# Will this change to a Trainium2 kernel pass its check?

The kernel runs 3 model parts in a row (granite350, mixerl, yuan) on the 8 cores of one Trainium2 chip. It is written with Tile and Bass and kept as a source tree under src/, which a build step joins into one file. The check builds it, runs it in the instruction-level simulator with the race detector on, and compares the outputs with a reference. The source before the change passes.

## The change

~~~diff
--- a/src/common/arena.py
+++ b/src/common/arena.py
@@ -6,7 +6,7 @@
 }
 GRANITE_W = {"g_wo": ((8, 128), BF), "g_wgu": ((8, 512), BF), "g_wd": ((2, 1024), BF)}
 MIXER_W = {"m_wtu": ((3, 512), BF), "m_wtd": ((4, 384), BF), "m_wup": ((8, 512), BF), "m_wdn": ((4, 1024), BF), "m_row": ((3, 128), BF), "m_vec": ((3, 128), BF)}
-YUAN_W = {"y_w": ((8, 1376), BF), "y_wd": ((6, 2048), BF), "y_stage": ((3, 1376), BF), "y_fold": ((2, 344), F32), "y_dg": ((2, 128), BF)}
+YUAN_W = {"y_w": ((8, 1376), BF), "y_wd": ((6, 2048), BF), "y_stage": ((3, 1376), BF), "y_fold": ((2, 344), F32)}
 KEPT = {
     "m_bs": ((3, 6), F32), "m_bg": ((3, 8, 6), F32), "g_yall0": ((8, 3, 128), BF), "g_yall1": ((8, 2, 128), BF), "g_yall2": ((8, 3, 128), BF), "m_yall": ((8, 3, 128), BF),
     "g_y": ((8, 128), BF), "m_y": ((3, 128), BF), "g_part": ((3, 1024), BF), "g_parts": ((3, 8, 128), BF),
--- a/src/order.py
+++ b/src/order.py
@@ -1,36 +1,35 @@
 ORDER = [
     ("consts",), ("turn", 0, 0), ("squares", 0), ("scales", 0), ("prepare",), ("turn", 1, 1), ("project", 0), ("squares", 1), ("turn", 2, 0),
     ("scales", 1), ("squares", 2), ("project", 1), ("rotate", 0), ("scales", 2), ("project", 2), ("rotate", 1), ("split", 0), ("rotate", 2),
-    ("others",), ("split", 1), ("peak", 0, 0), ("diag", 0), ("split", 2), ("row", 0), ("peak", 1, 0), ("turn", 3, 1), ("score", 0, 0), ("row", 1),
-    ("peak", 2, 0), ("peak", 2, 1), ("value", 0, 0), ("squares", 3), ("score", 1, 0), ("norm", 0), ("row", 2), ("mix", 0), ("scales", 3),
-    ("value", 1, 0), ("norm", 1), ("mvec",), ("send", 0), ("score", 2, 0), ("score", 2, 1), ("mix", 1), ("value", 2, 0), ("value", 2, 1), ("send", 1),
-    ("norm", 2), ("mix", 2), ("send", 2), ("project", 3), ("rotate", 3), ("turn", 4, 0), ("squares", 4), ("split", 3), ("scales", 4), ("resid", 0),
-    ("project", 4), ("squares", 5), ("rturn", 0), ("resid", 1), ("scales", 5), ("resid", 2), ("rturn", 1), ("turn", 5, 1), ("rotate", 4),
-    ("rturn", 2), ("peak", 3, 0), ("peak", 3, 1), ("project", 5), ("gate", 0), ("gscale", 0), ("rotate", 5), ("split", 4), ("gate", 1), ("gscale", 1),
-    ("hid", 0), ("hturn", 0), ("gscale", 2), ("gate", 2), ("hid", 1), ("down", 0), ("squares", 6), ("hid", 2), ("scales", 6), ("hturn", 1),
-    ("dsend", 0), ("turn", 6, 0), ("down", 1), ("hturn", 2), ("project", 6), ("dsend", 1), ("down", 2), ("split", 5), ("rotate", 6), ("split", 6),
-    ("dsend", 2), ("turn", 7, 1), ("add", 0), ("squares", 7), ("add", 1), ("row", 3), ("peak", 4, 0), ("peak", 4, 1), ("peak", 4, 2), ("scales", 7),
-    ("score", 3, 0), ("score", 3, 1), ("project", 7), ("rotate", 7), ("value", 3, 0), ("value", 3, 1), ("norm", 3), ("fold", 0, 0, 0), ("add", 2),
-    ("split", 7), ("mix", 3), ("mstat", 0), ("mstat", 1), ("mstat", 2), ("peak", 4, 3), ("fold", 0, 1, 1), ("mprep", 0), ("mprep", 1), ("row", 4),
-    ("peak", 5, 0), ("peak", 5, 1), ("send", 3), ("peak", 5, 2), ("home", 0), ("score", 4, 0), ("score", 4, 1), ("score", 4, 2), ("peak", 5, 3),
-    ("value", 4, 0), ("mcenter", 0), ("value", 4, 1), ("mcenter", 1), ("value", 4, 2), ("row", 5), ("mscale", 0), ("mcenter", 2), ("score", 5, 0),
-    ("score", 5, 1), ("score", 5, 2), ("mup", 0), ("value", 5, 0), ("mscale", 1), ("mscale", 2), ("norm", 4), ("value", 5, 1), ("mup", 1),
-    ("peak", 6, 0), ("mup", 2), ("peak", 6, 1), ("mix", 4), ("value", 5, 2), ("norm", 5), ("peak", 6, 2), ("mdn",), ("mix", 5), ("peak", 6, 3),
-    ("mprep", 2), ("mprep", 3), ("mout",), ("resid", 3), ("row", 6), ("send", 4), ("send", 5), ("peak", 7, 0), ("peak", 7, 1), ("rturn", 3),
-    ("peak", 7, 2), ("score", 6, 0), ("score", 6, 1), ("score", 6, 2), ("peak", 7, 3), ("value", 6, 0), ("score", 6, 3), ("value", 6, 1),
-    ("value", 6, 2), ("mbias",), ("row", 7), ("value", 6, 3), ("norm", 6), ("fold", 1, 0, 0), ("mix", 6), ("score", 7, 0), ("mdev",), ("score", 7, 1),
-    ("score", 7, 2), ("value", 7, 0), ("mcup", 0), ("fold", 1, 1, 0), ("mcup", 1), ("fold", 2, 0, 0), ("mrow",), ("send", 6), ("mcup", 2),
-    ("gscale", 3), ("fold", 2, 1, 0), ("mcor", 0), ("diag", 3), ("mcor", 1), ("mcup", 3), ("fold", 3, 0, 1), ("mcor", 2), ("value", 7, 1),
-    ("mcor", 3), ("value", 7, 2), ("gate", 3), ("mcdn", 0), ("mcdn", 1), ("mcdn", 2), ("fold", 3, 1, 1), ("score", 7, 3), ("fold", 4, 0, 0),
-    ("value", 7, 3), ("fold", 4, 1, 0), ("diag", 5), ("madd", 0), ("fold", 5, 0, 0), ("madd", 1), ("norm", 7), ("mhand", 0), ("hid", 3), ("mhand", 1),
-    ("resid", 4), ("resid", 5), ("show", 0), ("hturn", 3), ("rturn", 4), ("resid", 6), ("rturn", 5), ("down", 3), ("dsend", 3), ("fold", 5, 1, 1),
-    ("mix", 7), ("madd", 2), ("diag", 6), ("fold", 6, 0, 0), ("fold", 6, 1, 1), ("diag", 7), ("yscale",), ("fold", 7, 0, 1), ("fold", 7, 1, 1),
-    ("ygate", 0), ("send", 7), ("gscale", 4), ("gate", 4), ("gscale", 5), ("hid", 4), ("add", 3), ("gate", 5), ("hid", 5), ("hturn", 4), ("rturn", 6),
-    ("yrow",), ("ygate", 1), ("yact", 0), ("yact", 1), ("yhid", 0), ("down", 4), ("hturn", 5), ("dsend", 4), ("resid", 7), ("down", 5), ("ygate", 2),
-    ("dsend", 5), ("yact", 2), ("yhid", 1), ("ygate", 3), ("yact", 3), ("yhid", 2), ("ygate", 4), ("gscale", 6), ("yact", 4), ("yhid", 3),
-    ("gate", 6), ("hid", 6), ("rturn", 7), ("ygate", 5), ("yact", 5), ("yhid", 4), ("add", 4), ("add", 5), ("hturn", 6), ("home", 1), ("yhid", 5),
-    ("ydn", 0, 0), ("down", 6), ("dsend", 6), ("ydn", 0, 1), ("gscale", 7), ("gate", 7), ("hid", 7), ("ydn", 1, 0), ("hturn", 7), ("ydn", 1, 1),
-    ("add", 6), ("down", 7), ("show", 1), ("dsend", 7), ("yadd", 0, 0), ("yadd", 0, 1), ("yhome", 0, 0), ("yhome", 0, 1), ("yadd", 1, 0),
-    ("yhome", 1, 0), ("yadd", 1, 1), ("yhome", 1, 1), ("add", 7), ("home", 2), ("show", 2), ("show", 3), ("show", 4),
+    ("others",), ("split", 1), ("peak", 0, 0), ("split", 2), ("row", 0), ("peak", 1, 0), ("turn", 3, 1), ("score", 0, 0), ("row", 1), ("peak", 2, 0),
+    ("peak", 2, 1), ("value", 0, 0), ("squares", 3), ("score", 1, 0), ("norm", 0), ("row", 2), ("mix", 0), ("scales", 3), ("value", 1, 0),
+    ("norm", 1), ("mvec",), ("send", 0), ("score", 2, 0), ("score", 2, 1), ("mix", 1), ("value", 2, 0), ("value", 2, 1), ("send", 1), ("norm", 2),
+    ("mix", 2), ("send", 2), ("project", 3), ("rotate", 3), ("turn", 4, 0), ("squares", 4), ("resid", 0), ("scales", 4), ("rturn", 0), ("resid", 1),
+    ("resid", 2), ("rturn", 1), ("rturn", 2), ("project", 4), ("split", 3), ("turn", 5, 1), ("rotate", 4), ("gate", 0), ("gscale", 0), ("split", 4),
+    ("gate", 1), ("gscale", 1), ("gscale", 2), ("hid", 0), ("squares", 5), ("hturn", 0), ("gate", 2), ("scales", 5), ("hid", 1), ("hid", 2),
+    ("project", 5), ("rotate", 5), ("peak", 3, 0), ("peak", 3, 1), ("split", 5), ("row", 3), ("peak", 4, 0), ("peak", 4, 1), ("peak", 4, 2),
+    ("down", 0), ("squares", 6), ("hturn", 1), ("dsend", 0), ("turn", 6, 0), ("peak", 4, 3), ("turn", 7, 1), ("down", 1), ("scales", 6), ("hturn", 2),
+    ("squares", 7), ("dsend", 1), ("down", 2), ("project", 6), ("dsend", 2), ("score", 3, 0), ("score", 3, 1), ("rotate", 6), ("scales", 7),
+    ("add", 0), ("split", 6), ("project", 7), ("value", 3, 0), ("rotate", 7), ("value", 3, 1), ("row", 4), ("norm", 3), ("peak", 5, 0), ("add", 1),
+    ("split", 7), ("add", 2), ("mix", 3), ("score", 4, 0), ("score", 4, 1), ("mstat", 0), ("mstat", 1), ("mstat", 2), ("peak", 5, 1), ("score", 4, 2),
+    ("peak", 5, 2), ("value", 4, 0), ("peak", 5, 3), ("send", 3), ("home", 0), ("value", 4, 1), ("value", 4, 2), ("norm", 4), ("row", 5),
+    ("peak", 6, 0), ("mix", 4), ("peak", 6, 1), ("score", 5, 0), ("send", 4), ("score", 5, 1), ("score", 5, 2), ("peak", 6, 2), ("value", 5, 0),
+    ("peak", 6, 3), ("value", 5, 1), ("value", 5, 2), ("mcenter", 0), ("row", 6), ("mcenter", 1), ("mscale", 0), ("mcenter", 2), ("score", 6, 0),
+    ("score", 6, 1), ("score", 6, 2), ("mup", 0), ("value", 6, 0), ("mscale", 1), ("score", 6, 3), ("mup", 1), ("mscale", 2), ("value", 6, 1),
+    ("norm", 5), ("mup", 2), ("value", 6, 2), ("mix", 5), ("value", 6, 3), ("norm", 6), ("peak", 7, 0), ("peak", 7, 1), ("mdn",), ("mix", 6),
+    ("peak", 7, 2), ("peak", 7, 3), ("mout",), ("send", 5), ("resid", 3), ("resid", 4), ("row", 7), ("rturn", 3), ("mprep", 0), ("score", 7, 0),
+    ("mbias",), ("score", 7, 1), ("score", 7, 2), ("value", 7, 0), ("score", 7, 3), ("value", 7, 1), ("mprep", 1), ("value", 7, 2), ("value", 7, 3),
+    ("norm", 7), ("mcup", 0), ("mdev",), ("mcup", 1), ("mrow",), ("mcup", 2), ("mcor", 0), ("mcor", 1), ("send", 6), ("mcup", 3), ("gscale", 3),
+    ("mix", 7), ("mprep", 2), ("mcor", 2), ("gate", 3), ("fold", 0, 0), ("fold", 0, 1), ("hid", 3), ("rturn", 4), ("mprep", 3), ("fold", 1, 0),
+    ("hturn", 3), ("mcor", 3), ("down", 3), ("fold", 1, 1), ("mcdn", 0), ("mcdn", 1), ("mcdn", 2), ("fold", 2, 0), ("gate", 4), ("send", 7),
+    ("fold", 2, 1), ("madd", 0), ("fold", 3, 0), ("mhand", 0), ("fold", 3, 1), ("madd", 1), ("fold", 4, 0), ("mhand", 1), ("gscale", 4), ("resid", 5),
+    ("dsend", 3), ("hid", 4), ("resid", 6), ("rturn", 5), ("madd", 2), ("hturn", 4), ("show", 0), ("fold", 4, 1), ("resid", 7), ("down", 4),
+    ("yscale",), ("dsend", 4), ("fold", 5, 0), ("fold", 5, 1), ("rturn", 6), ("add", 3), ("fold", 6, 0), ("gscale", 5), ("fold", 6, 1), ("gate", 5),
+    ("fold", 7, 0), ("fold", 7, 1), ("hid", 5), ("ygate", 0), ("add", 4), ("hturn", 5), ("rturn", 7), ("yrow",), ("ygate", 1), ("gscale", 6),
+    ("yact", 0), ("yact", 1), ("home", 1), ("yhid", 0), ("down", 5), ("gate", 6), ("dsend", 5), ("hid", 6), ("ygate", 2), ("yact", 2), ("yhid", 1),
+    ("hturn", 6), ("ygate", 3), ("yact", 3), ("yhid", 2), ("down", 6), ("ygate", 4), ("dsend", 6), ("gscale", 7), ("yact", 4), ("yhid", 3),
+    ("gate", 7), ("show", 1), ("hid", 7), ("add", 5), ("ygate", 5), ("yact", 5), ("yhid", 4), ("hturn", 7), ("yhid", 5), ("ydn", 0, 0), ("down", 7),
+    ("dsend", 7), ("ydn", 0, 1), ("add", 6), ("ydn", 1, 0), ("ydn", 1, 1), ("yadd", 0, 0), ("yadd", 0, 1), ("yhome", 0, 0), ("add", 7),
+    ("yhome", 0, 1), ("home", 2), ("yadd", 1, 0), ("yhome", 1, 0), ("yadd", 1, 1), ("yhome", 1, 1), ("show", 2), ("show", 3), ("show", 4),
 ]
 
--- a/src/schedule.py
+++ b/src/schedule.py
@@ -14,7 +14,7 @@
     "mout": tokens.hand_out, "mprep": channels.prepare, "mdev": channels.deviations, "mrow": channels.rows, "mcup": channels.up, "mcor": channels.correct,
     "mbias": channels.add_bias, "mcdn": channels.down,
     "madd": mixer_finish.add, "mhand": mixer_finish.hand_over,
-    "diag": fold.diagonals, "fold": fold.fold, "yscale": gate.scales, "yrow": gate.rows, "ygate": gate.gate, "yact": gate.activate, "yhid": gate.hidden,
+    "fold": fold.fold, "yscale": gate.scales, "yrow": gate.rows, "ygate": gate.gate, "yact": gate.activate, "yhid": gate.hidden,
     "ydn": down.down, "yadd": down.add,
 }
 def load(k):
@@ -23,8 +23,8 @@
     tiles, last = granite_plan.later(k)
     stream.start(k, granite_plan.loads(k))
     stream.start(k, mixer_plan.first(k))
-    bursts = [tiles, [*last, *tokens], [*up, *gates(0)], [*down, *gates(1, 2, 3)], gates(4, 5, 6, 7), yuan_plan.downs(k)]
-    exchanges = k.mix_in[2], k.x1_in[2], k.stat_in[2], k.h2_in, k.yt_in
+    bursts = [tiles, [*last, *tokens], [*up, *down], gates(0, 1, 2, 3, 4), gates(5, 6, 7), yuan_plan.downs(k)]
+    exchanges = k.x1_in[2], k.stat_in[2], k.h2_in, k.parts_in["m"][2], k.yt_in
     stream.trickle(k, [*bursts[0], *(x for landed, burst in zip(exchanges, bursts[1:]) for x in (stream.until(landed), *burst))])
 def run(k):
     load(k)
--- a/src/yuan/fold.py
+++ b/src/yuan/fold.py
@@ -1,47 +1,21 @@
-from src.common import banks, columns, pe as group, stream
+from src.common import columns, stream
 from src.common.isa import A, F
 from src.yuan import plan
 from src.yuan.config import HIDDEN
 HALF = HIDDEN // 2
-def diagonals(k, c, at, left):
+def fold(k, c, h, at, left):
     nc, m = k.nc, k.t
     pe, act, dve, pool = at
-    nc.gpsimd.wait_ge(*left["columns"])
-    if "diagonals read" in left:
-        nc.gpsimd.wait_ge(*left["diagonals read"])
-    for q in range(2):
-        nc.gpsimd.tensor_scalar(out=m.y_dg[:, q], in0=m.ident[:], scalar1=columns.col(k, "y_g", 8 * q + c), scalar2=None, op0=A.mult).then_inc(k.pool, 1)
-    left["diagonals", c] = (k.pool, pool + 2)
-    return pe, act, dve, pool + 2
-def fold(k, c, h, on_pe, at, left):
-    nc, m = k.nc, k.t
-    pe, act, dve, pool = at
-    for engine in (nc.tensor,) if on_pe else (nc.scalar, nc.vector):
-        engine.wait_ge(*left["diagonals", c] if on_pe else left["columns"])
+    for engine in (nc.scalar, nc.vector):
+        engine.wait_ge(*left["columns"])
         stream.wait(k, engine, f"w{c}")
     for i in range(2):
         n, a = 4 * c + 2 * h + i, h * HIDDEN + i * HALF
         w, second, part = m.y_w[:, c, a : a + HALF], plan.second(k, c)[:, a : a + HALF], m.y_fold[:, i]
-        if on_pe:
-            bank = banks.take(k, left)
-            b = k.banks[bank][:, 0:HALF]
-            group.product(nc, b, [(m.y_dg[:, 0], w), (m.y_dg[:, 1], second)]).then_inc(k.pe, 1)
-            pe += 1
-            engine, copy = (nc.scalar, nc.scalar.copy) if i == 0 else (nc.vector, nc.vector.tensor_copy)
-            engine.wait_ge(k.pe, pe)
-            if n > 0:
-                engine.wait_ge(k.fold, n)
-            copy(w, b).then_inc(k.fold, 1)
-            banks.give(left, bank, (k.fold, n + 1))
-            left["diagonals read"] = (k.pe, pe)
-        else:
-            if n > 1:
-                nc.scalar.wait_ge(k.fold, n - 1)
-            nc.scalar.activation(out=part, in_=w, func=F.Copy, scale=columns.col(k, "y_g", c)).then_inc(k.act, 1)
-            act += 1
-            nc.vector.wait_ge(k.act, act)
-            if n > 0:
-                nc.vector.wait_ge(k.fold, n)
-            nc.vector.scalar_tensor_tensor(out=w, in0=second, scalar=columns.col(k, "y_g", 8 + c), in1=part, op0=A.mult, op1=A.add).then_inc(k.fold, 1)
-    return pe, act, dve, pool
+        if n > 1:
+            nc.scalar.wait_ge(k.fold, n - 1)
+        nc.scalar.activation(out=part, in_=w, func=F.Copy, scale=columns.col(k, "y_g", c)).then_inc(k.act, 1)
+        nc.vector.wait_ge(k.act, act + 1 + i)
+        nc.vector.scalar_tensor_tensor(out=w, in0=second, scalar=columns.col(k, "y_g", 8 + c), in1=part, op0=A.mult, op1=A.add).then_inc(k.fold, 1)
+    return pe, act + 2, dve, pool
 
~~~

## Review

Nothing has been printed so far beyond the change itself, which removes the diagonals step, rewrites fold, reorders ORDER and moves load bursts. Which files make up src/, so that the places that set memory, semaphores and queues can be found?

~~~text
$ wc -l src/*
    1 src/NAME
  206 src/build.py
   69 src/common/arena.py
    7 src/common/banks.py
   14 src/common/columns.py
   25 src/common/consts.py
   13 src/common/exchange.py
   25 src/common/home.py
    7 src/common/isa.py
   19 src/common/kit.py
   44 src/common/parts.py
   19 src/common/pe.py
   20 src/common/rms.py
   38 src/common/stream.py
   14 src/common/swiglu.py
  105 src/granite350/attend.py
    7 src/granite350/config.py
   63 src/granite350/ffn.py
   12 src/granite350/finish.py
   72 src/granite350/front.py
   48 src/granite350/output.py
   43 src/granite350/plan.py
   27 src/granite350/prepare.py
   16 src/granite350/scales.py
   21 src/main.py
  101 src/mixerl/channels.py
    2 src/mixerl/config.py
   28 src/mixerl/finish.py
   32 src/mixerl/norm.py
   14 src/mixerl/plan.py
   14 src/mixerl/prepare.py
   63 src/mixerl/tokens.py
   35 src/order.py
   45 src/outputs.py
   35 src/schedule.py
    5 src/yuan/config.py
   30 src/yuan/down.py
   46 src/yuan/fold.py
   64 src/yuan/gate.py
   17 src/yuan/plan.py
 1466 total
~~~

The list shows the files of src/, and schedule.py line 28 places a stream.until before each burst after the first. What do stream.until, trickle and wait do, and in which queue do they sit?

~~~text
$ cat -n src/common/stream.py | sed -n '1,38p'
1	from src.common.exchange import PIECE
2	ON_ACT = ("g_a", "cs0")
3	WINDOW = 6
4	LOAD = 16
5	def issue(k, load, sem):
6	    name, ready, dst, src = load
7	    queue = k.nc.scalar if name in ON_ACT else k.nc.sync
8	    if ready:
9	        queue.wait_ge(*ready)
10	    queue.dma_start(out=dst, in_=src).then_inc(sem, LOAD)
11	def start(k, loads):
12	    sems, counts = {}, {}
13	    for load in loads:
14	        name = load[0]
15	        if name not in sems:
16	            sems[name] = k.nc.alloc_semaphore(f"load {name}")
17	        issue(k, load, sems[name])
18	        counts.setdefault(name, set()).add(str(load[2]))
19	    k.there.update((name, [(sem, LOAD * len(counts[name]))]) for name, sem in sems.items())
20	def until(landed):
21	    return None, (landed, PIECE), None, None
22	def trickle(k, loads):
23	    sems = [k.nc.alloc_semaphore(f"load {i}") for i in range(WINDOW)]
24	    last, i = {}, 0
25	    for load in loads:
26	        if load[0] is None:
27	            k.nc.sync.wait_ge(*load[1])
28	            continue
29	        sem, before = sems[i % WINDOW], LOAD * (i // WINDOW)
30	        if before:
31	            k.nc.sync.wait_ge(sem, before)
32	        issue(k, load, sem)
33	        last.setdefault(load[0], {})[sem] = before + LOAD
34	        i += 1
35	    k.there.update((name, list(counts.items())) for name, counts in last.items())
36	def wait(k, engine, name):
37	    for sem, count in k.there[name]:
38	        engine.wait_ge(sem, count)
~~~

The list of files named arena.py, and the change drops the tile y_dg from a table there. Where are the tiles placed, which tiles share bytes, and does the removal shift the offsets of others?

~~~text
$ cat -n src/common/arena.py | sed -n '1,69p'
1	from types import SimpleNamespace
2	from src.common.isa import BANK, BF, F32, P
3	CONSTS = {
4	    "ident": ((128,), BF), "mask": ((128,), BF), "mask_t": ((2, 128), BF), "ones": ((128,), F32), "neg": ((128,), F32),
5	    "half": ((8,), F32), "onesb": ((128,), BF), "negb": ((128,), BF), "rows": ((128,), BF), "cols": ((45,), F32), "colb": ((16,), BF),
6	}
7	GRANITE_W = {"g_wo": ((8, 128), BF), "g_wgu": ((8, 512), BF), "g_wd": ((2, 1024), BF)}
8	MIXER_W = {"m_wtu": ((3, 512), BF), "m_wtd": ((4, 384), BF), "m_wup": ((8, 512), BF), "m_wdn": ((4, 1024), BF), "m_row": ((3, 128), BF), "m_vec": ((3, 128), BF)}
9	YUAN_W = {"y_w": ((8, 1376), BF), "y_wd": ((6, 2048), BF), "y_stage": ((3, 1376), BF), "y_fold": ((2, 344), F32), "y_dg": ((2, 128), BF)}
10	KEPT = {
11	    "m_bs": ((3, 6), F32), "m_bg": ((3, 8, 6), F32), "g_yall0": ((8, 3, 128), BF), "g_yall1": ((8, 2, 128), BF), "g_yall2": ((8, 3, 128), BF), "m_yall": ((8, 3, 128), BF),
12	    "g_y": ((8, 128), BF), "m_y": ((3, 128), BF), "g_part": ((3, 1024), BF), "g_parts": ((3, 8, 128), BF),
13	}
14	GRANITE_FRONT = {
15	    "g_x": ((8, 1024), BF), "g_wqkv": ((8, 256), BF), "g_gain": ((8,), BF), "g_ga": ((8,), F32), "g_cs": ((8, 2, 32), BF), "g_rstd": ((8,), F32), "g_xt": ((3, 8, 128), BF), "g_ss": ((8,), F32), "g_csr": ((3, 2, 32), F32), "g_t1": ((3, 2, 32), F32), "g_t2": ((3, 2, 32), F32),
16	    "g_qk": ((3, 192), BF), "g_q": ((8, 2, 128), BF), "g_k": ((1024,), BF), "g_v": ((8, 66), BF), "g_nmx": ((2, 2), F32),
17	    "g_nm": ((2,), BF), "g_p": ((8, 2, 128), BF), "g_rs": ((2,), F32), "g_mixn": ((128,), BF),
18	}
19	GRANITE_FFN = {
20	    "g_xs": ((8, 128), BF), "g_mix": ((8, 128), BF), "g_mixg": ((3, 8, 128), BF), "g_x1n": ((8, 128), F32), "g_x1b": ((2, 128), BF),
21	    "g_junk1": ((8, 128), BF), "g_x1": ((8, 65), F32), "g_x1g": ((3, 8, 65), F32), "g_hr": ((8,), F32), "g_cc": ((8,), F32),
22	    "g_th": ((256,), F32), "g_tmp": ((256,), F32), "g_hid": ((2, 256), BF), "g_hidt": ((2, 128), BF),
23	}
24	JUNK = {"y_w": YUAN_W["y_w"], "g_junk": ((1024,), BF)}
25	MIXER = {
26	    "m_h2g": ((8, 210), F32), "m_h": ((3, 128), F32), "m_hb": ((3, 128), BF), "m_u": ((4, 128), BF), "m_mv": ((3, 2), F32), "m_rs": ((3,), F32), "m_sh": ((3,), F32),
27	    "m_x2": ((3, 128), F32), "m_xb": ((3, 128), BF), "m_h2t": ((210,), F32), "m_hid": ((4, 384), BF), "m_srow": ((512,), BF), "m_bcol": ((4,), F32),
28	    "m_rh": ((2, 3), BF), "m_nm": ((3,), BF), "m_nrow": ((384,), BF), "m_rows": ((384,), F32), "m_junk": ((2, 128), BF), "y_t": ((130,), F32), "y_g": ((8, 130), F32),
29	    "m_parts": ((3, 8, 128), BF),
30	}
31	MIXER_PART = {"m_part": ((3, 1024), BF)}
32	MIXER_PRE = {"m_h2g": MIXER["m_h2g"], "m_pre": ((2, 384), F32)}
33	YUAN = {
34	    "y_hr": ((2,), F32), "y_r": ((2,), F32), "y_rh": ((2, 2), BF), "y_rows": ((256,), F32), "y_gh": ((3, 256), F32), "y_th": ((3, 256), F32),
35	    "y_hid": ((6, 256), BF),
36	}
37	YUAN_PARTS = {"y_part": ((4, 1024), BF), "y_parts": ((4, 8, 128), BF)}
38	YUAN_OUT = {"y_yall0": ((2, 8, 128), BF), "y_yall1": ((2, 8, 128), BF), "y_y": ((2, 2, 128), BF)}
39	LAYOUT = [
40	    ("consts", CONSTS, None), ("granite_w", GRANITE_W, None), ("mixer_w", MIXER_W, None), ("yuan_w", YUAN_W, None), ("kept", KEPT, None),
41	    ("junk", JUNK, "yuan_w"), ("front", GRANITE_FRONT, None), ("ffn", GRANITE_FFN, None), ("mixer", MIXER, "front"), ("mixer_part", MIXER_PART, "front"), ("mixer_pre", MIXER_PRE, "front"), ("yuan", {**MIXER, **YUAN}, "front"), ("yuan_out", YUAN_OUT, "front"),
42	    ("yuan_parts", YUAN_PARTS, "mixer_w"),
43	]
44	SIZE = {BF: 2, F32: 4}
45	def bytes_of(shape, dtype):
46	    n = SIZE[dtype]
47	    for d in shape:
48	        n *= d
49	    return (n + 31) // 32 * 32
50	def offsets():
51	    base, end, out = {}, 0, {}
52	    for region, tensors, on in LAYOUT:
53	        at = base[region] = end if on is None else base[on]
54	        for name, (shape, dtype) in tensors.items():
55	            out[name] = at
56	            at += bytes_of(shape, dtype)
57	        end = max(end, at)
58	    return out, end
59	def slab_of(nc):
60	    return nc.sbuf_tensor("slab", [P, offsets()[1] // 4], F32)
61	def open_slab(nc):
62	    table, size = offsets()
63	    start = nc.sbuf_base - size
64	    assert start % 32 == 0
65	    return SimpleNamespace(
66	        **{name: nc.alloc_sbuf_tensor_at(name, [P, *shape], dtype, offset=start + table[name])
67	           for name, (shape, dtype) in {name: x for _, tensors, _ in LAYOUT for name, x in tensors.items()}.items()})
68	def open_banks(nc):
69	    return [nc.alloc_psum_tensor(f"bank{i}", [P, BANK], F32) for i in range(8)]
~~~

The list of files named src/yuan/plan.py, which schedule.py calls for the gate and down loads. Into which tiles do these loads write, and with which waits or keys?

~~~text
$ cat -n src/yuan/plan.py | sed -n '1,17p'
1	from src.common.isa import P
2	from src.yuan.config import BLOCKS, HIDDEN, STAGES
3	ALL = ("core_a", "core_b", "hbm")
4	SPEC = {"yuan_w_gate": (None, ALL), "yuan_w_up": (None, ALL), "yuan_w_down": (ALL, None)}
5	def second(k, c):
6	    return k.t.y_w[:, c + 4] if c < 4 else k.t.y_stage[:, c % STAGES]
7	def gates(k, blocks):
8	    out = []
9	    for c in blocks:
10	        for half, to, row in ((0, k.t.y_w[:, c], c * P), (1, second(k, c), 1024 + c * P)):
11	            before = c - 4 if half == 0 else c - STAGES if c - STAGES >= 4 else -1
12	            for i, n in enumerate(("yuan_w_gate", "yuan_w_up")):
13	                ready = (k.fold, 4 * before + 2 * i + 2) if before >= 0 else None
14	                out.append((f"w{c}", ready, to[:, i * HIDDEN : i * HIDDEN + HIDDEN], k.ins[n][row : row + P]))
15	    return out
16	def downs(k):
17	    return [("wd", None, k.t.y_wd[0:n, j, b : b + 1024], k.ins["yuan_w_down"][a : a + n, b : b + 1024]) for j, (a, n) in enumerate(BLOCKS) for b in (0, 1024)]
~~~

The printed lines show sync waiting in order (stream.py 26-32) and front bytes shared by mixer and yuan tiles (arena.py 41). Hazards: (A) mixer tiles over live front tiles, (B) m_pre over m_h, (C) sync blocked behind the new landings, (D) fold counts. How do parts.py's rings count landings and credits?

~~~text
$ cat -n src/common/parts.py | sed -n '1,44p'
1	from src.common import banks, exchange, pe as group
2	from src.common.isa import A, F, P
3	RINGS = {"g": (3, 8), "m": (3, 3), "y": (4, 4)}
4	def place(k, ring, q):
5	    slots = RINGS[ring][0]
6	    s = q % slots
7	    part, parts = getattr(k.t, f"{ring}_part"), getattr(k.t, f"{ring}_parts")
8	    return part[:, s], parts[:, s], k.parts_in[ring][s], q // slots
9	def spread(k, ring, q, at, pair, left, ready, scale=None):
10	    nc = k.nc
11	    pe, act, dve, pool = at
12	    part, parts, landed, again = place(k, ring, q)
13	    if again:
14	        ok = k.parts_ok[q % RINGS[ring][0]]
15	        nc.vector.wait_ge(ok, exchange.CREDIT * again)
16	        nc.scalar.wait_ge(ok, exchange.CREDIT * again)
17	    a, b = (k.banks[x][:] for x in pair)
18	    nc.vector.wait_ge(k.pe, ready - 1)
19	    nc.scalar.wait_ge(k.pe, ready)
20	    if scale is None:
21	        nc.vector.tensor_copy(part[:, 0:512], a).then_inc(k.dve, 1)
22	        nc.scalar.copy(part[:, 512:1024], b).then_inc(k.act, 1)
23	    else:
24	        nc.vector.tensor_scalar(out=part[:, 0:512], in0=a, scalar1=scale, scalar2=None, op0=A.mult).then_inc(k.dve, 1)
25	        nc.scalar.activation(out=part[:, 512:1024], in_=b, func=F.Copy, scale=scale).then_inc(k.act, 1)
26	    banks.give(left, pair[0], (k.dve, dve + 1))
27	    banks.give(left, pair[1], (k.act, act + 1))
28	    nc.gpsimd.wait_ge(k.dve, dve + 1)
29	    nc.gpsimd.wait_ge(k.act, act + 1)
30	    exchange.scatter(k, parts, part, landed)
31	    return pe, act + 1, dve + 1, pool
32	def collect(k, ring, q, at, left):
33	    nc = k.nc
34	    _, parts, landed, again = place(k, ring, q)
35	    bank = banks.take(k, left)
36	    nc.tensor.wait_ge(landed, exchange.PIECE * (again + 1))
37	    group.total(nc, k.banks[bank][:, 0:P], parts, k.t.ident).then_inc(k.pe, 1)
38	    left["parts read", ring, q] = (k.pe, at[0] + 1)
39	    return (at[0] + 1, at[1], at[2], at[3]), bank
40	def release(k, ring, q, left):
41	    slots, pieces = RINGS[ring]
42	    if q + slots < pieces:
43	        k.nc.gpsimd.wait_ge(*left["parts read", ring, q])
44	        exchange.credit(k, k.parts_ok[q % slots])
~~~

Those printed lines show m_pre placed directly after m_h2g (arena.py line 32), over the bytes of m_h, m_hb and part of m_u. For hazard (B), which waits in channels.py stand before m_pre is written, and who reads it?

~~~text
$ cat -n src/mixerl/channels.py | sed -n '1,80p'
1	from src.common import banks, columns, exchange, parts, pe as group, rms, stream
2	from src.common.isa import A, BF, F, P
3	from src.mixerl.config import EPS, TILES
4	def prepare(k, j, at, left):
5	    nc, m = k.nc, k.t
6	    pe, act, dve, pool = at
7	    cols = slice(j * P, j * P + P)
8	    stream.wait(k, nc.tensor, "w_up")
9	    nc.tensor.wait_ge(*left["columns"])
10	    pair = [banks.take(k, left) for _ in range(2)]
11	    row, col = k.banks[pair[0]][0:1, 0:P], k.banks[pair[1]][:, 0:1]
12	    group.product(nc, row, [(m.colb[:, r : r + 1], m.m_wup[:, r, cols]) for r in range(8)]).then_inc(k.pe, 1)
13	    group.product(nc, col, [(m.m_wup[:, r, cols], m.colb[:, 8 + r : 9 + r]) for r in range(8)]).then_inc(k.pe, 1)
14	    nc.scalar.wait_ge(k.pe, pe + 1)
15	    nc.scalar.copy(m.m_srow[0:1, cols], row).then_inc(k.act, 1)
16	    nc.vector.wait_ge(k.pe, pe + 2)
17	    nc.vector.tensor_tensor(out=m.m_bcol[:, j : j + 1], in0=col, in1=columns.col(k, "b_up", j), op=A.add).then_inc(k.dve, 1)
18	    left["s row", j], left["bias column", j] = (k.act, act + 1), (k.dve, dve + 1)
19	    banks.give(left, pair[0], left["s row", j])
20	    banks.give(left, pair[1], left["bias column", j])
21	    return pe + 2, act + 1, dve + 1, pool
22	def up(k, j, at, left):
23	    nc, m = k.nc, k.t
24	    bank = left["m_hid in", j] = banks.take(k, left)
25	    b = k.banks[bank][:, 0 : TILES * P]
26	    nc.tensor.wait_ge(k.h2_in, exchange.PIECE)
27	    for r in range(8):
28	        nc.tensor.matmul(b, lhsT=m.m_wup[:, r, j * P : j * P + P], rhs=m.m_h2g[:, r, 0:192].bitcast(BF), start=r == 0, stop=False)
29	    return at
30	def deviations(k, at, left):
31	    nc, m = k.nc, k.t
32	    pe, act, dve, pool = at
33	    nc.vector.wait_ge(k.h2_in, exchange.PIECE)
34	    for i in range(TILES):
35	        nc.vector.bn_aggr(out=m.m_mv[:, i], in_=m.m_h2g[:, :, 192 + 6 * i : 198 + 6 * i]).then_inc(k.dve, 1)
36	    nc.gpsimd.wait_ge(k.dve, dve + 3)
37	    rms.inverse_root(k, at, m.m_mv[:, :, 1], m.m_rs[:], EPS)
38	    nc.vector.wait_ge(k.dve, dve + 3)
39	    nc.vector.tensor_tensor(out=m.m_nm[:], in0=m.m_sh[:], in1=m.m_mv[:, :, 0], op=A.subtract).then_inc(k.dve, 1)
40	    nc.vector.wait_ge(k.pool, pool + 2)
41	    nc.vector.tensor_copy(m.m_rh[:, 0], m.m_rs[:]).then_inc(k.dve, 1)
42	    nc.vector.wait_ge(k.dve, dve + 5)
43	    nc.vector.tensor_tensor(out=m.m_rh[:, 1], in0=m.m_rs[:], in1=m.m_rh[:, 0], op=A.subtract).then_inc(k.dve, 1)
44	    left["m deviations"] = (k.dve, dve + 6)
45	    return pe, act, dve + 6, pool + 2
46	def rows(k, at, left):
47	    nc, m = k.nc, k.t
48	    pe, act, dve, pool = at
49	    pair = [banks.take(k, left) for _ in range(2)]
50	    b = [k.banks[x] for x in pair]
51	    nc.tensor.wait_ge(*left["m deviations"])
52	    for i in range(TILES):
53	        nc.tensor.matmul(b[0][0:1, i * P : i * P + P], lhsT=m.m_nm[:, i : i + 1], rhs=m.ident[:], start=i == 0, stop=i == TILES - 1)
54	    mm = group.spread(nc, b[1], [[m.m_rh[:, q, i : i + 1] for q in range(2)] for i in range(TILES)], m.ident)
55	    mm.then_inc(k.pe, 1)
56	    nc.scalar.wait_ge(k.pe, pe + 1)
57	    nc.scalar.copy(m.m_nrow[0:1, :], b[0][0:1, 0 : TILES * P]).then_inc(k.act, 1)
58	    nc.scalar.copy(m.m_rows[:], b[1][:, 0 : TILES * P]).then_inc(k.act, 1)
59	    left["n row"], left["r rows"] = (k.act, act + 1), (k.act, act + 2)
60	    banks.give(left, pair[0], left["n row"])
61	    banks.give(left, pair[1], left["r rows"])
62	    return pe + 1, act + 2, dve, pool
63	def correct(k, j, at, left):
64	    nc, m = k.nc, k.t
65	    pe, act, dve, pool = at
66	    bank = left["m_hid in", j]
67	    b, pre = k.banks[bank][:, 0 : TILES * P], m.m_pre[:, j % 2]
68	    nc.tensor.wait_ge(*left["s row", j])
69	    nc.tensor.wait_ge(*left["n row"])
70	    nc.tensor.matmul(b, lhsT=m.m_srow[0:1, j * P : j * P + P], rhs=m.m_nrow[0:1, :], start=False, stop=True).then_inc(k.pe, 1)
71	    nc.vector.wait_ge(*left["r rows"])
72	    if j > 1:
73	        nc.vector.wait_ge(*left["hid", j - 2])
74	    nc.vector.wait_ge(k.pe, pe + 1)
75	    nc.vector.tensor_tensor(out=pre, in0=b, in1=m.m_rows[:], op=A.mult).then_inc(k.dve, 1)
76	    nc.scalar.wait_ge(*left["bias column", j])
77	    nc.scalar.wait_ge(k.dve, dve + 1)
78	    nc.scalar.activation(out=m.m_hid[:, j], in_=pre, func=F.Gelu_apprx_tanh, bias=m.m_bcol[:, j : j + 1]).then_inc(k.act, 1)
79	    left["hid", j] = (k.act, act + 1)
80	    banks.give(left, bank, (k.dve, dve + 1))
~~~

Those printed lines did not show when g_x, g_wqkv, g_xt and g_cs are last read, which hazard (A) needs. On which engines and with which waits do front.turn, project, rotate and split use them?

~~~text
$ cat -n src/granite350/front.py | sed -n '1,72p'
1	from src.common import banks, pe as group, stream
2	from src.common.isa import A, BF, F, P
3	SLOTS = 3
4	def turn(k, t, on_act, at, left):
5	    nc, m, s = k.nc, k.t, t % SLOTS
6	    pe, act, dve, pool = at
7	    bank = left["front", t] = banks.take(k, left)
8	    b, to = k.banks[bank][:].bitcast(BF), m.g_xt[:, s].rearrange("p c n -> p (c n)")
9	    nc.tensor.wait_ge(*left["ident"])
10	    stream.wait(k, nc.tensor, f"x{t}")
11	    group.turn(nc, b, [m.g_x[:, t, c::8] for c in range(8)], m.ident).then_inc(k.pe, 1)
12	    if not on_act:
13	        nc.vector.wait_ge(k.pe, pe + 1)
14	        nc.vector.tensor_copy(to, b).then_inc(k.dve, 1)
15	        left["x turned", t] = (k.dve, dve + 1)
16	        return pe + 1, act, dve + 1, pool
17	    nc.scalar.wait_ge(k.pe, pe + 1)
18	    nc.scalar.copy(to, b).then_inc(k.act, 1)
19	    left["x turned", t] = (k.act, act + 1)
20	    return pe + 1, act + 1, dve, pool
21	def project(k, t, at, left):
22	    nc, m, s = k.nc, k.t, t % SLOTS
23	    pe, act, dve, pool = at
24	    qkv = k.banks[left["front", t]][:, 0:256]
25	    rstd = m.g_rstd[:, t : t + 1]
26	    nc.tensor.wait_ge(*left["x turned", t])
27	    for folded in left["w_qkv"]:
28	        nc.tensor.wait_ge(*folded)
29	    group.product(nc, qkv, [(m.g_xt[:, s, c], m.g_wqkv[:, c]) for c in range(8)]).then_inc(k.pe, 1)
30	    nc.gpsimd.wait_ge(*left["rstd", t])
31	    if t >= SLOTS:
32	        nc.gpsimd.wait_ge(*left["bank read", t - SLOTS])
33	    stream.wait(k, nc.gpsimd, "cs0" if t < 3 else "cs1")
34	    nc.gpsimd.tensor_scalar(out=m.g_csr[:, s], in0=m.g_cs[:, t], scalar1=rstd, scalar2=None, op0=A.mult).then_inc(k.pool, 1)
35	    left["projected", t], left["scaled tables", t] = (k.pe, pe + 1), (k.pool, pool + 1)
36	    return pe + 1, act, dve, pool + 1
37	def rotate(k, t, at, left):
38	    nc, m, s = k.nc, k.t, t % SLOTS
39	    pe, act, dve, pool = at
40	    qkv = k.banks[left["front", t]][:, 0:256]
41	    nc.vector.wait_ge(*left["scaled tables", t])
42	    nc.vector.wait_ge(*left["projected", t])
43	    z = qkv[:, 0:192].rearrange("p (h s n) -> p h s n", h=3, s=2)
44	    cos = m.g_csr[:, s, 0:1].unsqueeze(1).broadcast_to([P, 3, 2, 32])
45	    nc.vector.wait_ge(*left["rotation"])
46	    nc.vector.tensor_tensor(out=m.g_t1[:], in0=z, in1=cos, op=A.mult).then_inc(k.dve, 1)
47	    sin = m.g_csr[:, s, 1:2].broadcast_to([P, 3, 32])
48	    for half in range(2):
49	        nc.vector.scalar_tensor_tensor(out=m.g_t2[:, :, half], in0=z[:, :, 1 - half], scalar=2.0 * half - 1.0, in1=sin, op0=A.mult, op1=A.mult).then_inc(k.dve, 1)
50	    nc.vector.wait_ge(k.dve, dve + 3)
51	    nc.vector.tensor_tensor(out=m.g_qk[:, s].rearrange("p (h s n) -> p h s n", h=3, s=2), in0=m.g_t1[:], in1=m.g_t2[:], op=A.add).then_inc(k.dve, 1)
52	    left["bank read", t] = (k.dve, dve + 3)
53	    left["rotated", t] = left["rotation"] = (k.dve, dve + 4)
54	    return pe, act, dve + 4, pool
55	def split(k, t, at, left):
56	    nc, m, s = k.nc, k.t, t % SLOTS
57	    pe, act, dve, pool = at
58	    b = k.banks[left["front", t]]
59	    bank = b[:].bitcast(BF)
60	    nc.scalar.wait_ge(*left["rstd", t])
61	    nc.scalar.wait_ge(*left["bank read", t])
62	    nc.scalar.activation(out=m.g_v[:, t, 0:64], in_=b[:, 192:256], func=F.Copy, scale=m.g_rstd[:, t : t + 1]).then_inc(k.act, 1)
63	    nc.tensor.wait_ge(*left["rotated", t])
64	    nc.tensor.wait_ge(k.act, act + 1)
65	    group.turn(nc, bank, [m.g_qk[:, s, h * 64 : h * 64 + 64] for h in range(3)], m.ident).then_inc(k.pe, 1)
66	    nc.scalar.wait_ge(k.pe, pe + 1)
67	    nc.scalar.copy(m.g_q[0:64, t].rearrange("p h n -> p (h n)"), bank[0:64, 0:256]).then_inc(k.act, 1)
68	    nc.scalar.copy(m.g_k[0:64, t * P : t * P + P], bank[0:64, 256:384]).then_inc(k.act, 1)
69	    left["v", t] = (k.act, act + 1)
70	    left["qk", t] = (k.act, act + 3)
71	    banks.give(left, left["front", t], left["qk", t])
72	    return pe + 1, act + 3, dve, pool
~~~

channels.py and front.py show front slots guarded by PE order (turn, project, split) and m_pre guarded by hid and pe waits (channels.py 71-74). Ring m has three slots for three pieces. The printed lines did not show what the burst named last holds. For hazard (C), which loads does granite350/plan.py put into tiles, which no exchange holds back, and which into last, now held back until x1_in[2]?

~~~text
$ cat -n src/granite350/plan.py | sed -n '1,43p'
1	from src.common.columns import ROWS
2	from src.common.home import ARMS
3	from src.common.isa import CORES, P
4	ALL, QUADS = ("core_a", "core_b", "hbm"), ("core_a", "core_b")
5	SPEC = {
6	    "granite350_w_q": (None, ALL), "granite350_w_k": (None, QUADS), "granite350_w_v": (None, QUADS), "granite350_w_o": (None, ALL),
7	    "granite350_w_gate": (None, ALL), "granite350_w_up": (None, ALL), "granite350_w_down": (ALL, None), "granite350_g_m": (ALL,),
8	}
9	OUT = [(0, 3), (3, 5), (5, 8)]
10	def sources(k):
11	    g = {n[len("granite350_") :]: v for n, v in k.ins.items() if n.startswith("granite350_")}
12	    return g, lambda name: g[name].rearrange("(c p) n -> p c n", p=P)
13	def tables(k, name, a, b):
14	    return [(name, None, k.t.g_cs[:, a:b, i], sources(k)[1](n)[:, a:b]) for i, n in enumerate(("cos", "sin"))]
15	def loads(k):
16	    m = k.t
17	    g, rows = sources(k)
18	    def x(*tiles):
19	        return [(f"x{t}", None, m.g_x[:, t], g["x"][t * P : t * P + P]) for t in tiles]
20	    def row(to, name):
21	        src = k.ins[name].rearrange("(c p) -> c p", p=P)
22	        return "rows", None, m.rows[ROWS[to] : ROWS[to] + src.shape[0], :], src
23	    yield from x(0)
24	    yield "g_a", None, m.g_gain[:], g["g_a"].rearrange("(p c) -> p c", p=P)
25	    yield from tables(k, "cs0", 0, 3)
26	    for n, a, b in (("w_q", 0, 128), ("w_k", 128, 192), ("w_v", 192, 256)):
27	        yield "w_qkv", None, m.g_wqkv[:, :, a:b], g[n].rearrange("(p c) n -> p c n", p=P)
28	    yield from x(1, 2)
29	    for to, n in (("g_m", "granite350_g_m"), ("b_tu", "mixerl_b_tu0"), ("b_td", "mixerl_b_td0"), ("b_up", "mixerl_b_c0up"), ("y_g", "yuan_g_m"), ("g_c", "mixerl_g_c0"), ("b_c", "mixerl_b_c0")):
30	        yield row(to, n)
31	    for arm in k.nc.sync.switch_core_id(n=ARMS):
32	        core = arm.logical % CORES
33	        yield "xs", None, m.g_xs[:], rows("x")[:, :, core * P : core * P + P]
34	        yield "rows", None, m.rows[ROWS["g_own"] : ROWS["g_own"] + 1, :], k.ins["mixerl_g_c0"].rearrange("(c p) -> c p", p=P)[core : core + 1]
35	    yield "w_o", None, m.g_wo[:], rows("w_o")
36	    yield from x(3)
37	    for n, a in (("w_gate", 0), ("w_up", 256)):
38	        yield "w_gu", None, m.g_wgu[:, :, a : a + 256], rows(n)
39	def later(k):
40	    m = k.t
41	    g, rows = sources(k)
42	    x = [(f"x{t}", None, m.g_x[:, t], g["x"][t * P : t * P + P]) for t in range(4, 8)]
43	    return tables(k, "cs1", 3, 8) + x[0:2], [("w_d", None, m.g_wd[:, c], rows("w_down")[:, c]) for c in range(2)] + x[2:4]
~~~

Those printed lines did not show the mix and x1 exchanges. For a lost wait on two-slot or three-slot tiles and for hazard (C), what do send_mix, residual and turn in output.py wait on?

~~~text
$ cat -n src/granite350/output.py | sed -n '1,48p'
1	from src.common import banks, columns, exchange, pe as group, stream
2	from src.common.isa import A, BF, F, P
3	from src.granite350.config import RESIDUAL, SLOTS, TILES
4	def send_mix(k, t, at, left):
5	    nc, m, s = k.nc, k.t, t % SLOTS
6	    nc.gpsimd.wait_ge(*left["mix", t])
7	    if t >= SLOTS:
8	        nc.gpsimd.wait_ge(k.mix_ok[s], exchange.CREDIT * (t // SLOTS))
9	    exchange.gather(k, m.g_mixg[:, s], m.g_mix[:, t], k.mix_in[s])
10	    return at
11	def residual(k, t, at, left):
12	    nc, m, s = k.nc, k.t, t % SLOTS
13	    pe, act, dve, pool = at
14	    bank = banks.take(k, left)
15	    b = k.banks[bank][:, 0:P]
16	    stream.wait(k, nc.tensor, "w_o")
17	    nc.tensor.wait_ge(k.mix_in[s], exchange.PIECE * (t // SLOTS + 1))
18	    group.product(nc, b, [(m.g_mixg[:, s, r], m.g_wo[:, r]) for r in range(8)]).then_inc(k.pe, 1)
19	    stream.wait(k, nc.vector, "xs")
20	    nc.vector.wait_ge(k.pe, pe + 1)
21	    nc.vector.scalar_tensor_tensor(out=m.g_x1n[:, t], in0=b, scalar=RESIDUAL, in1=m.g_xs[:, t], op0=A.mult, op1=A.add).then_inc(k.dve, 1)
22	    nc.vector.wait_ge(k.dve, dve + 1)
23	    nc.vector.tensor_copy(m.g_x1b[:, t % 2], m.g_x1n[:, t]).then_inc(k.dve, 1)
24	    nc.scalar.wait_ge(k.dve, dve + 1)
25	    stat = m.g_x1[:, t, 64:65]
26	    nc.scalar.activation(out=m.g_junk1[:, t], in_=m.g_x1n[:, t], func=F.Square, scale=2.0**-4, accum_out=stat).then_inc(k.act, 1)
27	    banks.give(left, bank, (k.dve, dve + 1))
28	    left["x1", t], left["mix read", t] = (k.dve, dve + 2), (k.pe, pe + 1)
29	    return pe + 1, act + 1, dve + 2, pool
30	def turn(k, t, at, left):
31	    nc, m, s = k.nc, k.t, t % SLOTS
32	    pe, act, dve, pool = at
33	    bank = banks.take(k, left)
34	    b = k.banks[bank][:].bitcast(BF)[:, 0:P]
35	    nc.tensor.wait_ge(*left["x1", t])
36	    group.turn(nc, b, [m.g_x1b[:, t % 2]], m.ident).then_inc(k.pe, 1)
37	    nc.scalar.wait_ge(*left["columns"])
38	    nc.scalar.wait_ge(k.pe, pe + 1)
39	    nc.scalar.activation(out=m.g_x1[:, t, 0:64].bitcast(BF), in_=b, func=F.Copy, scale=columns.col(k, "g_m")).then_inc(k.act, 1)
40	    banks.give(left, bank, (k.act, act + 1))
41	    nc.gpsimd.wait_ge(k.act, act + 1)
42	    if t >= SLOTS:
43	        nc.gpsimd.wait_ge(k.x1_ok[s], exchange.CREDIT * (t // SLOTS))
44	    exchange.gather(k, m.g_x1g[:, s], m.g_x1[:, t], k.x1_in[s])
45	    if t + SLOTS < TILES:
46	        nc.gpsimd.wait_ge(*left["mix read", t])
47	        exchange.credit(k, k.mix_ok[s])
48	    return pe + 1, act + 1, dve, pool
~~~

Those printed lines did not show the feed-forward tiles g_hid, g_hidt, g_th and g_tmp, which arena.py lines 20-22 give few slots. Which waits in ffn.py guard these slots when gscale, gate, hid and hturn run in another order?

~~~text
$ cat -n src/granite350/ffn.py | sed -n '1,63p'
1	from src.common import banks, exchange, parts, pe as group, rms, stream, swiglu
2	from src.common.isa import BF, P
3	from src.granite350.config import EPS, HIDDEN, SLOTS, TILES
4	def scales(k, t, at, left):
5	    m, s = k.t, t % SLOTS
6	    landed = (k.x1_in[s], exchange.PIECE * (t // SLOTS + 1))
7	    at = rms.gate_scales(k, at, m.g_x1g[:, s, :, 64:65].rearrange("p r o -> p (r o)"), m.g_hr[:, t : t + 1], m.g_cc[:, t : t + 1], EPS, landed)
8	    left["scales read", t] = (k.dve, at[2])
9	    left["gate scales", t] = at[3]
10	    return at
11	def gate(k, t, at, left):
12	    nc, m, s = k.nc, k.t, t % SLOTS
13	    pe, act, dve, pool = at
14	    x = [m.g_x1g[:, s, r, 0:64].bitcast(BF) for r in range(8)]
15	    stream.wait(k, nc.tensor, "w_gu")
16	    nc.tensor.wait_ge(k.x1_in[s], exchange.PIECE * (t // SLOTS + 1))
17	    pair = left["gate banks", t] = [None, None]
18	    for half, c in enumerate((0, HIDDEN)):
19	        bank = pair[half] = banks.take(k, left)
20	        group.product(nc, k.banks[bank][:, 0:HIDDEN], [(x[r], m.g_wgu[:, r, c : c + HIDDEN]) for r in range(8)]).then_inc(k.pe, 1)
21	    left["gates", t] = pe
22	    left["x1 read", t] = (k.pe, pe + 2)
23	    return pe + 2, act, dve, pool
24	def hidden(k, t, at, left):
25	    m, pe, pool = k.t, left["gates", t], left["gate scales", t]
26	    if t > 0:
27	        k.nc.scalar.wait_ge(*left["hidden", t - 1])
28	    g, u = (k.banks[b][:, 0:HIDDEN] for b in left["gate banks", t])
29	    at = swiglu.activate(k, at, g, u, m.g_hr[:, t : t + 1], m.g_cc[:, t : t + 1], m.g_th[:], m.g_tmp[:], m.g_hid[:, t % 2], (pool - 1, pool, pe + 1, pe + 2))
30	    left["hidden", t] = (k.dve, at[2])
31	    for bank, ready in zip(left["gate banks", t], (at[2] - 1, at[2])):
32	        banks.give(left, bank, (k.dve, ready))
33	    return at
34	def turn(k, t, at, left):
35	    nc, m = k.nc, k.t
36	    pe, act, dve, pool = at
37	    bank = banks.take(k, left)
38	    b = k.banks[bank][:].bitcast(BF)[:, 0:HIDDEN]
39	    nc.tensor.wait_ge(*left["hidden", t])
40	    group.turn(nc, b, [m.g_hid[:, t % 2, j * P : j * P + P] for j in range(2)], m.ident).then_inc(k.pe, 1)
41	    nc.scalar.wait_ge(k.pe, pe + 1)
42	    nc.scalar.copy(m.g_hidt[:].rearrange("p j n -> p (j n)"), b).then_inc(k.act, 1)
43	    left["turned", t] = (k.act, act + 1)
44	    banks.give(left, bank, left["turned", t])
45	    return pe + 1, act + 1, dve, pool
46	def down(k, t, at, left):
47	    nc, m = k.nc, k.t
48	    pe, act, dve, pool = at
49	    stream.wait(k, nc.tensor, "w_d")
50	    nc.tensor.wait_ge(*left["turned", t])
51	    pair = left["down banks", t] = [None, None]
52	    for half in range(2):
53	        b = pair[half] = banks.take(k, left)
54	        group.product(nc, k.banks[b][:], [(m.g_hidt[:, j], m.g_wd[:, j, half * 512 : half * 512 + 512]) for j in range(2)]).then_inc(k.pe, 1)
55	    left["down", t] = pe + 2
56	    return pe + 2, act, dve, pool
57	def send_parts(k, t, at, left):
58	    at = parts.spread(k, "g", t, at, left["down banks", t], left, left["down", t])
59	    if t + SLOTS < TILES:
60	        k.nc.gpsimd.wait_ge(*left["x1 read", t])
61	        k.nc.gpsimd.wait_ge(*left["scales read", t])
62	        exchange.credit(k, k.x1_ok[t % SLOTS])
63	    return at
~~~

Those printed lines did not show the attention tiles g_nmx, g_nm, g_rs and g_p. Which waits in attend.py guard them when peak, row, score, value, norm and mix of different rows are interleaved in another way?

~~~text
$ cat -n src/granite350/attend.py | sed -n '1,80p'
1	from src.common import banks, pe as group
2	from src.common.isa import A, BF, F, P, X
3	from src.granite350.config import SCALE
4	def jobs(t):
5	    n = (t + 1) * P
6	    return [(0, 2, 0, n)] if t < 2 else [(h, h + 1, a, min(a + 512, n)) for h in range(2) for a in range(0, n, 512)]
7	def peak(k, t, j, at, left):
8	    nc, m = k.nc, k.t
9	    pe, act, dve, pool = at
10	    number = banks.take(k, left)
11	    bank = k.banks[number]
12	    h0, h1, a, b = jobs(t)[j]
13	    w = b - a
14	    if t == 0:
15	        nc.tensor.wait_ge(*left["masks"])
16	        nc.tensor.wait_ge(*left["operands"])
17	    nc.tensor.wait_ge(*left["qk", t])
18	    for h in range(h0, h1):
19	        s = bank[:, (h - h0) * w : (h - h0) * w + w]
20	        mm = nc.tensor.matmul(s, lhsT=m.g_q[:, t, h], rhs=m.g_k[:, a:b], start=True, stop=b <= t * P)
21	        if b > t * P:
22	            mm = nc.tensor.matmul(s[:, w - P : w], lhsT=m.ident[:], rhs=m.mask[:], start=False, stop=True)
23	    mm.then_inc(k.pe, 1)
24	    to = m.g_nm[:, h0:h1] if t < 4 else m.g_nmx[:, h0, a // 512 : a // 512 + 1]
25	    nc.vector.wait_ge(k.pe, pe + 1)
26	    nc.vector.tensor_reduce(out=to, in_=bank[:, 0 : (h1 - h0) * w].rearrange("p (h n) -> p h n", n=w), axis=X, op=A.max, negate=True).then_inc(k.dve, 1)
27	    dve += 1
28	    banks.give(left, number, (k.dve, dve))
29	    if t >= 4 and j == 3:
30	        nc.vector.wait_ge(k.dve, dve)
31	        nc.vector.tensor_tensor(out=m.g_nm[:], in0=m.g_nmx[:, :, 0], in1=m.g_nmx[:, :, 1], op=A.min).then_inc(k.dve, 1)
32	        dve += 1
33	    left["peaks", t] = (k.dve, dve)
34	    return pe + 1, act, dve, pool
35	def row(k, t, at, left):
36	    nc, m = k.nc, k.t
37	    pe, act, dve, pool = at
38	    number = banks.take(k, left)
39	    bank = k.banks[number]
40	    nc.tensor.wait_ge(*left["peaks", t])
41	    for h in range(2):
42	        mm = nc.tensor.matmul(bank[64:65, h * P : h * P + P], lhsT=m.g_nm[:, h : h + 1], rhs=m.ident[:], start=True, stop=True)
43	    mm.then_inc(k.pe, 1)
44	    nc.scalar.wait_ge(k.pe, pe + 1)
45	    nc.scalar.copy(m.g_q[64:65, t].rearrange("p h n -> p (h n)"), bank[64:65, 0:256]).then_inc(k.act, 1)
46	    left["row", t] = (k.act, act + 1)
47	    banks.give(left, number, left["row", t])
48	    return pe + 1, act + 1, dve, pool
49	def pairs(t):
50	    return [range(2 * p, min(2 * p + 2, t + 1)) for p in range((t + 2) // 2)]
51	def score(k, t, p, at, left):
52	    nc, m = k.nc, k.t
53	    pe, act, dve, pool = at
54	    keys, bank = pairs(t)[p], banks.take(k, left)
55	    s = k.banks[bank]
56	    nc.tensor.wait_ge(*left["row", t])
57	    for j in keys:
58	        c = (j % 2) * 256
59	        mm = nc.tensor.matmul(s[:, c : c + 256], lhsT=m.g_k[:, j * P : j * P + P], rhs=m.g_q[:, t].rearrange("p h n -> p (h n)"), start=True, stop=j < t)
60	        if j == t:
61	            mm = nc.tensor.matmul(s[:, c : c + 256], lhsT=m.ident[:], rhs=m.mask_t[:].rearrange("p h n -> p (h n)"), start=False, stop=True)
62	    mm.then_inc(k.pe, 1)
63	    if ("weights read", p) in left:
64	        nc.scalar.wait_ge(*left["weights read", p])
65	    nc.scalar.wait_ge(k.pe, pe + 1)
66	    nc.scalar.activation(out=m.g_p[:, keys[0] : keys[-1] + 1].rearrange("p j h n -> p (j h n)"), in_=s[:, 0 : len(keys) * 256], func=F.Exp, scale=SCALE).then_inc(k.act, 1)
67	    left["weights", t, p] = (k.act, act + 1)
68	    banks.give(left, bank, left["weights", t, p])
69	    return pe + 1, act + 1, dve, pool
70	def value(k, t, p, at, left):
71	    nc, m = k.nc, k.t
72	    pe, act, dve, pool = at
73	    if p == 0:
74	        left["mixed in", t] = banks.take(k, left)
75	        nc.tensor.wait_ge(*left["v", t])
76	    pv = k.banks[left["mixed in", t]]
77	    nc.tensor.wait_ge(*left["weights", t, p])
78	    for j in pairs(t)[p]:
79	        for h in range(2):
80	            mm = nc.tensor.matmul(pv[:, h * 128 : h * 128 + 65], lhsT=m.g_p[:, j, h], rhs=m.g_v[:, j, 0:65], start=j + h == 0, stop=(j, h) == (t, 1))
~~~

Those printed lines stopped at line 80 of attend.py, which has 105 lines. What do its last lines show of norm and mix, and of the tile g_mixn that arena.py line 17 gives a single slot?

~~~text
$ cat -n src/granite350/attend.py | sed -n '81,105p'
81	    mm.then_inc(k.pe, 1)
82	    left["mixed", t] = left["weights read", p] = (k.pe, pe + 1)
83	    return pe + 1, act, dve, pool
84	def norm(k, t, at, left):
85	    nc, m = k.nc, k.t
86	    pe, act, dve, pool = at
87	    both = k.banks[left["mixed in", t]][:, 0:256].rearrange("p (h n) -> p h n", h=2)
88	    nc.vector.wait_ge(*left["mixed", t])
89	    nc.vector.reciprocal(m.g_rs[:], both[:, :, 64:65].rearrange("p h o -> p (h o)")).then_inc(k.dve, 1)
90	    nc.vector.wait_ge(k.dve, dve + 1)
91	    r = m.g_rs[:].unsqueeze(2).broadcast_to([P, 2, 64])
92	    nc.vector.tensor_tensor(out=m.g_mixn[:].rearrange("p (h n) -> p h n", h=2), in0=both[:, :, 0:64], in1=r, op=A.mult).then_inc(k.dve, 1)
93	    left["normed", t] = (k.dve, dve + 2)
94	    return pe, act, dve + 2, pool
95	def mix(k, t, at, left):
96	    nc, m = k.nc, k.t
97	    pe, act, dve, pool = at
98	    b = k.banks[left["mixed in", t]][:].bitcast(BF)[:, 0:P]
99	    nc.tensor.wait_ge(*left["normed", t])
100	    group.turn(nc, b, [m.g_mixn[:]], m.ident).then_inc(k.pe, 1)
101	    nc.scalar.wait_ge(k.pe, pe + 1)
102	    nc.scalar.copy(m.g_mix[:, t], b).then_inc(k.act, 1)
103	    left["mix", t] = (k.act, act + 1)
104	    banks.give(left, left["mixed in", t], left["mix", t])
105	    return pe + 1, act + 1, dve, pool
~~~

Those lines closed much: g_mixn is guarded by mix before the last value of the next row, g_hid by hturn two back before gate, g_x1b by rturn two back before resid; the new ORDER keeps these. Burst last holds w_d, x6, x7, used after rturn 2. Does the changed kernel pass the check?

## Verdict

1. The change folds on ACT and DVE alone, drops y_dg (512 bytes, so alignment holds), reorders ORDER and moves the load bursts.
2. Fold counts: DVE is now the one incrementer in fold.py, four per block, 32 in total. ACT waits for n-1 before reusing y_fold; plan.py 13 thresholds still follow the reads.
3. Sync blocking: w_d, x6 and x7 wait for x1_in[2]; turn 6 and down 0 follow rturn 2. w_up follows stat_in[2], used after mout. w0-w4 follow h2_in; w4 waits for fold 2, which needs w0. w5-w7 follow mcdn 2; ring m has no second round (parts.py 3).
4. Slots guarded by PE order: rturn t-2 before resid t, hturn t-2 before gate t, down t-1 before hturn t, mix t-1 before the last value t, row t-1 before peak t, value t-1 before score t, split t-3 before project t. ORDER keeps each.
5. Credits: dsend t-3 and rturn t-3 precede their waiters.
6. Overlays: rotate 7 and split 7 precede mstat, so g_x, g_xt and g_qk are dead before mixer writes; mcor follows mup and mdn, so m_pre is safe; mix 7 precedes yscale.
7. The heaviest risk is step 4. No hazard fires; remote queue depth was not read, likely harmless.

Forecast: passes.

## The check

~~~text
tile_stack_granite350_mixerl_yuan.py: 38 modules, 1272 lines
Relative error of output 0 in the simulator: 1.579e-03
Relative error of output 1 in the simulator: 3.446e-03
Relative error of output 2 in the simulator: 4.530e-03
1 passed
~~~

## What the pass rests on

The run answered that the changed kernel passes, with errors of at most 4.530e-03. The y_fold slots now carry each of the 32 products from ACT to DVE, so the wait on k.fold before ACT writes may be the decisive one. What are the exact lines of the changed fold.py around that wait?

~~~text
$ cat -n src/yuan/fold.py | sed -n '1,21p'
1	from src.common import columns, stream
2	from src.common.isa import A, F
3	from src.yuan import plan
4	from src.yuan.config import HIDDEN
5	HALF = HIDDEN // 2
6	def fold(k, c, h, at, left):
7	    nc, m = k.nc, k.t
8	    pe, act, dve, pool = at
9	    for engine in (nc.scalar, nc.vector):
10	        engine.wait_ge(*left["columns"])
11	        stream.wait(k, engine, f"w{c}")
12	    for i in range(2):
13	        n, a = 4 * c + 2 * h + i, h * HIDDEN + i * HALF
14	        w, second, part = m.y_w[:, c, a : a + HALF], plan.second(k, c)[:, a : a + HALF], m.y_fold[:, i]
15	        if n > 1:
16	            nc.scalar.wait_ge(k.fold, n - 1)
17	        nc.scalar.activation(out=part, in_=w, func=F.Copy, scale=columns.col(k, "y_g", c)).then_inc(k.act, 1)
18	        nc.vector.wait_ge(k.act, act + 1 + i)
19	        nc.vector.scalar_tensor_tensor(out=w, in0=second, scalar=columns.col(k, "y_g", 8 + c), in1=part, op0=A.mult, op1=A.add).then_inc(k.fold, 1)
20	    return pe, act + 2, dve, pool
~~~

The run passed but does not show how races are judged. Where in lib/concourse does the detector stand, so that it becomes clear whether it goes by order or by the times of the run?

~~~text
$ grep -rnE 'RaceCondition|vector.clock|happens.before' lib/concourse
(library or docs, not printed)
~~~

The grep pointed to race_detector.pyi lines 41-54, where semaphore races and others are kinds of the race error, but those lines did not show how order is judged. Line 16 of fold.py is the one wait on k.fold in fold, and it is ACT that waits there. Without it, does the detector report y_fold?

y_fold has two slots for 32 products. Lines 15-16 of src/yuan/fold.py hold ACT until DVE has finished product n-2, the last reader of the slot that ACT writes next. In the new ORDER fold 0 0 stands directly before fold 0 1, so without the wait nothing on ACT orders its write of slot 0 for n=2 after the DVE read for n=0; line 18 orders the opposite direction. The run should end in a data race on y_fold.

~~~diff
--- a/src/yuan/fold.py
+++ b/src/yuan/fold.py
@@ -12,8 +12,6 @@
     for i in range(2):
         n, a = 4 * c + 2 * h + i, h * HIDDEN + i * HALF
         w, second, part = m.y_w[:, c, a : a + HALF], plan.second(k, c)[:, a : a + HALF], m.y_fold[:, i]
-        if n > 1:
-            nc.scalar.wait_ge(k.fold, n - 1)
         nc.scalar.activation(out=part, in_=w, func=F.Copy, scale=columns.col(k, "y_g", c)).then_inc(k.act, 1)
         nc.vector.wait_ge(k.act, act + 1 + i)
         nc.vector.scalar_tensor_tensor(out=w, in0=second, scalar=columns.col(k, "y_g", 8 + c), in1=part, op0=A.mult, op1=A.add).then_inc(k.fold, 1)
~~~

The build should succeed and the race detector should stop the simulator with RaceCondition: an ACT write of y_fold in fold.py likely conflicts with the DVE read of the same slot two products earlier.

~~~text
tile_stack_granite350_mixerl_yuan.py: 38 modules, 1270 lines
E   concourse.bass_interp.WorkerRaceCondition: Worker process crashed during simulation: 1 (exit code 1), 2 (exit code 1), 3 (exit code 1), 4 (exit code 1), 5 (exit code 1), 6 (exit code 1), 7 (exit code 1), 8 (exit code 1)
E   Worker 1 raised bass_rust.RaceCondition: Single-core race (core 0)
E   WRITE(timed_kernel/y_fold_117) without proper synchronization with prior op READ(timed_kernel/y_fold_117) which is DVE instruction #160, but this WRITE is only synchronized with DVE instructions through #159.
E   Prior Instruction I-2885 : DVE TensorScalarPtr wait:S[act]>=108 out=[dt.bfloat16@timed_kernel/y_w_114_set:[[11008, 128], [1, 344]]] in=[dt.bfloat16@timed_kernel/y_w_114_set+5504:[[11008, 128], [1, 344]], dt.float32@timed_kernel/cols_103_set+20:[[45, 128], [1, 1]], dt.float32@timed_kernel/y_fold_117_set:[[688, 128], [1, 344]]] op0=AluOpType.mult reverse0=False op1=AluOpType.add reverse1=False apply_transpose=False is_tensor_scalar_addr=False is_scalar_tensor_tensor=True is_tensor_tensor_scan=False negate_second_output=False  update:S[fold]++1 layer=timed_kernel
E   Current Instruction I-2899 : ACT Activation wait:S[load 0]>=80 out=[dt.float32@timed_kernel/y_fold_117_set:[[688, 128], [1, 344]]] in=[dt.bfloat16@timed_kernel/y_w_114_set+688:[[11008, 128], [1, 344]], 0, dt.float32@timed_kernel/cols_103_set+12:[[45, 128], [1, 1]], 0] func=ActivationFunctionType.Copy  update:S[act]++1 layer=timed_kernel
E   Prior READ AP: PhysicalAccessPattern(ap=[[688, 128], [1, 344]], offset=0, dtype=dt.float32, dynamic_ap_info=None, memref='timed_kernel/y_fold_117', memsetref='timed_kernel/y_fold_117_set', shape_register=None, bass_ap=None)
E   Current WRITE AP: PhysicalAccessPattern(ap=[[688, 128], [1, 344]], offset=0, dtype=dt.float32, dynamic_ap_info=None, memref='timed_kernel/y_fold_117', memsetref='timed_kernel/y_fold_117_set', shape_register=None, bass_ap=None)
E   Shadow view of prior READ:1021
E   Shadow view of current WRITE:1021
E   Prior Instruction Traceback:
E     File "test_sim_stack_granite350_mixerl_yuan.py", line 1161, in test_tile_stack_granite350_mixerl_yuan
E       _rtest()
E     File "test_sim_stack_granite350_mixerl_yuan.py", line 867, in test_tile_stack_granite350_mixerl_yuan
E       _ret = tile_stack_granite350_mixerl_yuan_kernel(tc, ins, outs)
E     File "src/main.py:16, in tile_stack_granite350_mixerl_yuan_kernel
E       schedule__run(k)
E     File "src/schedule.py:35, in schedule__run
E       at = schedule__STEPS[what](k, *args, at, left)
E     File "src/yuan/fold.py:17, in yuan_fold__fold
E       nc.vector.scalar_tensor_tensor(out=w, in0=second, scalar=common_columns__col(k, "y_g", 8 + c), in1=part, op0=common_isa__A.mult, op1=common_isa__A.add).then_inc(k.fold, 1)
E   Current Instruction Traceback:
E     File "test_sim_stack_granite350_mixerl_yuan.py", line 1161, in test_tile_stack_granite350_mixerl_yuan
E       _rtest()
E     File "test_sim_stack_granite350_mixerl_yuan.py", line 867, in test_tile_stack_granite350_mixerl_yuan
E       _ret = tile_stack_granite350_mixerl_yuan_kernel(tc, ins, outs)
E     File "src/main.py:16, in tile_stack_granite350_mixerl_yuan_kernel
E       schedule__run(k)
E     File "src/schedule.py:35, in schedule__run
E       at = schedule__STEPS[what](k, *args, at, left)
E     File "src/yuan/fold.py:15, in yuan_fold__fold
E       nc.scalar.activation(out=part, in_=w, func=common_isa__F.Copy, scale=common_columns__col(k, "y_g", c)).then_inc(k.act, 1)
E   caused by RuntimeError: in instruction I-2899: OpDebugInfo(OpDebugInfoData { op_name: None, tensorizer_id: None, filename: Some("tile_stack_granite350_mixerl_yuan.py"), lineno: Some(1054), bass_funcname: Some("yuan_fold__fold"), kernel_name: Some("test_tile_stack_granite350_mixerl_yuan:timed_kernel"), 
E   (The other workers' errors are in this exception's `raised`, and on stderr.)
1 failed
~~~

## Why

In the changed src/yuan/fold.py, ACT writes a scaled product into one of the two y_fold slots, and DVE, after a wait on the act semaphore, reads it and increments fold. From n=2 on, ACT first waits for fold to reach n-1, so the DVE read for n-2 is complete. The changed kernel passed; with only this wait removed, the race detector raised RaceCondition for the ACT write of y_fold at n=2 against the DVE read at n=0. That isolates this wait, which the source before the change had too; the runs do not isolate the new ORDER, the moved load bursts or the removal of y_dg.

To carry away: where ACT refilled a y_fold slot after waiting for fold to count product n-2, the kernel held, and the changed kernel without that wait raced.

Read before the verdict: src/common/stream.py:1-38, src/common/arena.py:1-69, src/yuan/plan.py:1-17, src/common/parts.py:1-44, src/mixerl/channels.py:1-80, src/granite350/front.py:1-72, src/granite350/plan.py:1-43, src/granite350/output.py:1-48, src/granite350/ffn.py:1-63, src/granite350/attend.py:1-80, src/granite350/attend.py:81-105.
